# Will this change to a Trainium2 kernel pass its check?

The kernel runs 3 model parts in a row (gpt2xl, stablelm, starcoder3) on the 8 cores of one Trainium2 chip. It is written with Tile and Bass and kept as a source tree under src/, which a build step joins into one file. The check builds it, runs it in the instruction-level simulator with the race detector on, and compares the outputs with a reference. The source before the change passes.

## The change

~~~diff
--- a/src/gpt2xl/attention.py
+++ b/src/gpt2xl/attention.py
@@ -22,7 +22,7 @@
     turned = cx.arena.bank("tr", [128, u.j + 1, 128], BF16)
     for b in range(u.j + 1):
         mm.transpose(cx, turned[:, b, :], u.p[:, 128 * b : 128 * b + 128])
-    u.pt = cx.arena.tile("pt", [128, u.j + 1, 128], BF16, u.at % 3)
+    u.pt = cx.arena.tile("pt", [128, u.j + 1, 128], BF16, u.at % 2)
     evac.copy(cx, u.pt, turned)
 def values(cx, st, u):
     if u.h == 0:
--- a/src/gpt2xl/head24.py
+++ b/src/gpt2xl/head24.py
@@ -8,8 +8,10 @@
     cx.nc.gpsimd.memset(st.q24[64:128], 0.0)
     st.k24 = cx.arena.tile("k24", [128, 768], BF16)
     cx.nc.gpsimd.memset(st.k24[64:128], 0.0)
-    st.keys24 = cx.arena.tile("keys24", [96, 768], F32)
-    cx.nc.gpsimd.iota(st.keys24, [[16, 8], [128, 6], [1, 16]], base=0, channel_multiplier=0, allow_small_or_imprecise_dtypes=True)
+    keys = cx.arena.tile("keys24", [96, 768], F32)
+    cx.nc.gpsimd.iota(keys, [[16, 8], [128, 6], [1, 16]], base=0, channel_multiplier=0, allow_small_or_imprecise_dtypes=True)
+    st.mask24 = cx.arena.tile("mask24", [96, 768], BF16)
+    cx.nc.vector.tensor_scalar(st.mask24, keys, st.tok24, MASKED, ALU.is_gt, ALU.mult)
 def project(cx, st):
     w = st.w24
     acc = cx.arena.bank("acc", [96, 2, 64], F32)
@@ -20,8 +22,6 @@
     acc = cx.arena.bank("acc", [64, 96], F32)
     mm.accumulate(cx, acc, [(w[k][:, 0, :], st.hTo[:, k, :]) for k, _ in KP])
     qkv.scaled(cx, st.q24[0:64], acc, cx.vec("q24")[0:64])
-    st.mask24 = cx.arena.tile("mask24", [96, 768], BF16)
-    cx.nc.vector.tensor_scalar(st.mask24, st.keys24, st.tok24, MASKED, ALU.is_gt, ALU.mult)
     yield
 def attend(cx, st):
     nc, ident, kv = cx.nc, cx.consts.ident, cx.ex.boxes["kv24"]
--- a/src/gpt2xl/ln1.py
+++ b/src/gpt2xl/ln1.py
@@ -8,7 +8,7 @@
             t = st.x[j] = cx.arena.tile("xo", [96, D], BF16)
             cx.stream.load(t, [(t[OWN * i : OWN * i + OWN], x[cx.own(128 * i, OWN, OWN), :]) for i in range(TILES)], queues)
         else:
-            t = st.x[j] = cx.arena.tile("x", [128, D], BF16, j)
+            t = st.x[j] = cx.arena.tile("x", [128, D], BF16, j % 5)
             cx.stream.load(t, [(t, x[128 * j : 128 * j + 128, :])], queues)
 def start(cx, st):
     st.hT = cx.arena.tile("hT", [128, 13, 768], BF16)
@@ -22,7 +22,7 @@
     st.stats |= {j: (box[:, j, 0:1], box[:, j, 1:2]) for j in range(TILES)}
 def normalize(cx, st, js):
     for j in js:
-        n = st.n[j] = cx.arena.tile("no" if j == "own" else "n", list(st.x[j].shape), BF16, 0 if j == "own" else j % 4)
+        n = st.n[j] = cx.arena.tile("no" if j == "own" else "n", list(st.x[j].shape), BF16, 0 if j == "own" else j % 3)
         norms.normalize(cx, n, st.x[j], *st.stats[j], act=j in (1, 3, 5))
         yield
 def columns(cx, st, js, ring):
--- a/src/gpt2xl/plan.py
+++ b/src/gpt2xl/plan.py
@@ -3,29 +3,29 @@
 from src.common.context import BF16, F32
 from src.common.stream import Weights
 from src.gpt2xl.config import CHUNKS, D, FF_LOCAL, FF_OWN, LAST_HEAD, QKV, own_span, span
-LN2_PHASES = {"A": ("attn", "attn"), "B": ("ob", "mlpA")}
+LN2_PHASES = {"A": ("qkv", "qkv"), "B": ("ob", "dn")}
 REGIONS = [
-    Region("x", 3200, "ln1", "qkv", 6), Region("n", 3200, "ln1", "qkv", 4), Region("xo", 3200, "ln1", "qkv"), Region("no", 3200, "ln1", "qkv"),
+    Region("x", 3200, "ln1", "qkv", 5), Region("n", 3200, "ln1", "qkv", 3), Region("xo", 3200, "ln1", "qkv"), Region("no", 3200, "ln1", "qkv"),
     Region("hT", 19968, "ln1", "qkv"), Region("hTo", 2496, "ln1", "qkv"), Region("xbT", 4992, "ln1", "ob"),
     Region("w3", 14976, "ln1", "qkv"), Region("w2", 3328, "ln1", "qkv"), Region("w24", 4992, "ln1", "qkv"), Region("wo", 41600, "ln1", "ob"),
-    Region("wup", 19968, "ln1", "mlpB"), Region("wupL", 6656, "ln1", "mlpA"),
+    Region("wup", 19968, "ln1", "mlpB"), Region("wupL", 6656, "ln1", "dn"),
     Region("wdn", 19200, "attn", "l3c"), Region("wdnL", 6400, "attn", "l3c"),
     Region("qk", 1536, "ln1", "attn", 5), Region("v", 2304, "ln1", "attn"),
-    Region("p", 1536, "qkv", "attn", 3), Region("pt", 1536, "qkv", "attn", 3), Region("mixr", 384, "qkv", "attn", 2),
+    Region("p", 1536, "qkv", "attn", 3), Region("pt", 1536, "qkv", "attn", 2), Region("mixr", 384, "qkv", "attn", 2),
     Region("small", 32, "ln1", "l3c", 9),
-    Region("p24", 1536, "attn", "attn"), Region("pt24", 1536, "attn", "attn"),
+    Region("p24", 1536, "qkv", "qkv"), Region("pt24", 1536, "qkv", "qkv"),
     Region("kvr", 256, "qkv", "attn"), Region("q24", 192, "ln1", "attn"), Region("k24", 1536, "ln1", "attn"),
-    Region("mask24", 1536, "qkv", "attn"), Region("keys24", 3072, "ln1", "qkv"), Region("tok24", 4, "ln1", "qkv"),
-    Region("mixT", 2496, "ln1", "ob"), Region("h2o", 2496, "attn", "mlpA"),
-    Region("hidA", 3072, "mlpA", "mlpA"), Region("hidB", 6144, "mlpB", "l3c"), Region("hidL", 384, "attn", "l3c"),
-    Region("part", 4096, "mlpA", "l3c", 2), Region("xd", 4992, "attn", "l3c"),
-    Region("y0T", 2496, "mlpA", "l3c"), Region("y0r", 3200, "mlpA", "l3c"), Region("y0rB", 3200, "l3b", "l3c", 2),
+    Region("mask24", 1536, "ln1", "qkv"), Region("keys24", 3072, "ln1", "ln1"), Region("tok24", 4, "ln1", "ln1"),
+    Region("mixT", 2496, "ln1", "ob"), Region("h2o", 2496, "qkv", "dn"),
+    Region("hidA", 3072, "attn", "dn"), Region("hidB", 6144, "mlpB", "l3c"), Region("hidL", 384, "qkv", "l3c"),
+    Region("part", 4096, "dn", "l3c", 2), Region("xd", 4992, "qkv", "l3c"),
+    Region("y0T", 2496, "dn", "l3c"), Region("y0r", 3200, "dn", "l3c"), Region("y0rB", 3200, "l3b", "l3c", 2),
     Region("bv", 384, "ln1", "qkv"), Region("bkv", 256, "ln1", "qkv"),
     *(Region("ln2" + c + s, n * own_span(c)[1] * 13, *LN2_PHASES[c]) for c in CHUNKS for s, n in (("_x", 4), ("_t", 4), ("_sq", 2))),
     *(Region("ln2" + c + s, 4 * own_span(c)[1], *LN2_PHASES[c]) for c in CHUNKS for s in ("_mean", "_rstd", "_bits")),
 ]
-BOXES = {"stats1": ([128, 6, 2], "ln1", "qkv", F32), "kv24": ([96, 8, 128], "ln1", "attn"), "mix": ([128, 8, QKV], "ln1", "ob"), "h2A": ([128, 8, 13, 32], "ln1", "mlpA")}
-MIDDLE_BOXES = {"stats2": ([128, 2, 2], "ob", "l2n", F32), "h2B": ([128, 8, 13, 64], "ob", "mlpB"), **{f"part{j}": ([128, D], "ob", "mlpA") for j in (0, 1)},
+BOXES = {"stats1": ([128, 6, 2], "ln1", "qkv", F32), "kv24": ([96, 8, 128], "ln1", "attn"), "mix": ([128, 8, QKV], "ln1", "ob"), "h2A": ([128, 8, 13, 32], "ln1", "attn")}
+MIDDLE_BOXES = {"stats2": ([128, 2, 2], "ob", "l2n", F32), "h2B": ([128, 8, 13, 64], "ob", "mlpB"), **{f"part{j}": ([128, D], "ob", "dn") for j in (0, 1)},
                 "y0_0": ([128, D], "ob", "l3a"), "y0_1": ([128, D], "ob", "l2n")}
 LATE_BOXES = {f"part{j}": ([128, D], "l3a", "l3c") for j in range(2, 6)}
 PUSHES, MIDDLE_PUSHES, LATE_PUSHES = 1 + 1 + 6 + 1, 1 + 2 + 2 + 1, 8
--- a/src/schedule.py
+++ b/src/schedule.py
@@ -11,7 +11,7 @@
 from src.stablelm import down as down2, gate_up, norm as norm2, output as output2, plan as plan2
 from src.stablelm.config import D as D2
 from src.starcoder3 import cache, mix, norm as norm3, oproj as oproj3, plan as plan3, qkv as qkv3, scores
-PHASES = ["ln1", "qkv", "attn", "ob", "mlpA", "mlpB", "l2n", "l2a", "l2b", "l3a", "l3b", "l3c"]
+PHASES = ["ln1", "qkv", "attn", "ob", "dn", "mlpB", "l2n", "l2a", "l2b", "l3a", "l3b", "l3c"]
 RINGS = {"acc": [(0, 1), (1, 1)], "tr": [(2, 1)], "mix": [(3, 1)], "wide": [(4, 2), (6, 2)], "half": [(4, 1), (6, 1)],
          "quad": [(4, 1), (5, 1), (6, 1), (7, 1)], "odd": [(5, 1), (7, 1)], "triple": [(4, 3)], "pair": [(0, 2)]}
 BOXES2 = plan2.BOXES | plan3.EARLY_BOXES
@@ -56,11 +56,12 @@
         gathered1 = nc.dram_tensor("y1_gathered", [2, 128, D2], BF16)
         cx.ex.open(tiles(cx, plan.MIDDLE_BOXES), plan.MIDDLE_PUSHES)
         st.y0 = {j: cx.ex.boxes[f"y0_{j}"] if j < 2 else gathered[j - 2] for j in range(6)}
+        st.y0T = cx.arena.tile("y0T", [128, 13, 96], BF16)
+        run_stages(oproj.chunk(cx, st, "B"))
+        weave(chain(mlp_down.tile(cx, st, "A", 0), mlp_down.tile(cx, st, "A", 1)), ln2.chunk(cx, st, "B"))
+        run_stages(mlp_up.local(cx, st, "B"), mlp_down.finish(cx, st, "A", (0, 1)))
         plan2.down_loads(cx, st2)
-        weave(mlp_up.chunk(cx, st, "A"), (ln2.chunk(cx, st, "B"), 2))
-        st.y0T = cx.arena.tile("y0T", [128, 13, 96], BF16)
-        run_stages(mlp_down.tile(cx, st, "A", 0), mlp_down.tile(cx, st, "A", 1), mlp_up.local(cx, st, "B"))
-        weave(mlp_up.chunk(cx, st, "B"), mlp_down.finish(cx, st, "A", (0, 1)))
+        run_stages(mlp_up.chunk(cx, st, "B"))
         plan3.query_loads(cx, st3, after=st.y0[1])
         plan3.value_loads(cx, st3)
         cx.ex.open(tiles(cx, BOXES2), plan2.PUSHES + plan3.EARLY_PUSHES)
@@ -78,29 +79,27 @@
     ln1.statistics(cx, st)
     cx.vec.turn(cx, vectors[0])
     run_stages(ln1.normalize(cx, st, a), ln1.columns(cx, st, a, "quad"), qkv.third_head(cx, st))
-    weave(qkv.chunk(cx, st, a), (chain(ln1.normalize(cx, st, b), ln1.columns(cx, st, b, "odd")), 2))
-    second = chain(ln1.normalize(cx, st, c), ln1.columns(cx, st, c, "odd"), ln1.normalize(cx, st, ("own",)), ln1.columns(cx, st, "own", "odd"))
+    weave(qkv.chunk(cx, st, a), (chain(ln1.normalize(cx, st, ("own", *b)), ln1.columns(cx, st, "own", "odd"), ln1.columns(cx, st, b, "odd")), 2))
+    second = chain(head24.project(cx, st), ln1.normalize(cx, st, c), ln1.columns(cx, st, c, "odd"), ln1.residual(cx, st))
     weave(qkv.chunk(cx, st, b), (attention.tiles(cx, st, a), 2), (second, 2))
-    weave(qkv.chunk(cx, st, c), chain(head24.project(cx, st), ln1.residual(cx, st)), (attention.tiles(cx, st, b), 2))
-    plan.down_loads(cx, st)
-    plan2.gate_up_loads(cx, st2, (0, 1, 2, 3))
-    plan3.key_value_loads(cx, st3)
     for v in vectors[1:]:
         cx.vec.turn(cx, v)
     ln2.start(cx, st)
     mlp_up.start(cx, st)
-    weave(attention.tiles(cx, st, c), chain(head24.attend(cx, st), oproj.chunk(cx, st, "A")))
-    norm = ln2.chunk(cx, st, "A")
-    steps(norm, 3)
-    weave(norm, oproj.chunk(cx, st, "B"))
+    to_norm = chain(head24.attend(cx, st), oproj.chunk(cx, st, "A"), ln2.chunk(cx, st, "A"))
+    weave(qkv.chunk(cx, st, c), (attention.tiles(cx, st, b), 2), (to_norm, 2))
+    plan.down_loads(cx, st)
+    plan2.gate_up_loads(cx, st2, (0, 1, 2, 3))
+    plan3.key_value_loads(cx, st3)
     run_stages(mlp_up.local(cx, st, "A"))
+    weave(mlp_up.chunk(cx, st, "A"), (attention.tiles(cx, st, c), 2))
 def third_layer(cx, st, st2, st3):
     weave(norm3.run(cx, st3, st.y0[0]), mlp_down.tile(cx, st, "B", 2))
     run_stages(qkv3.run(cx, st3))
-    weave(norm3.residual(cx, st3), mlp_down.tile(cx, st, "B", 3))
-    weave(chain(scores.queries(cx, st3), scores.new_keys(cx, st3), scores.run(cx, st3)), mlp_down.tile(cx, st, "B", 4))
-    weave(mix.run(cx, st3), mlp_down.tile(cx, st, "B", 5))
-    run_stages(mlp_down.finish(cx, st, "B", (2, 3)), output2.run(cx, st2, st.rows["A"]), mlp_down.finish(cx, st, "B", (4, 5)))
+    run_stages(norm3.residual(cx, st3), output2.run(cx, st2, st.rows["A"]), mlp_down.tile(cx, st, "B", 3))
+    weave(chain(scores.queries(cx, st3), scores.new_keys(cx, st3), scores.run(cx, st3)), chain(mlp_down.tile(cx, st, "B", 4), mlp_down.tile(cx, st, "B", 5)))
+    weave(mix.run(cx, st3), mlp_down.finish(cx, st, "B", (2, 3)))
+    run_stages(mlp_down.finish(cx, st, "B", (4, 5)))
     run_stages(mix.columns(cx, st3), oproj3.run(cx, st3))
 def tiles(cx, boxes):
     return {n: cx.arena.tile("box_" + n, s, *(t or [BF16])) for n, (s, _, _, *t) in boxes.items()}
--- a/src/stablelm/plan.py
+++ b/src/stablelm/plan.py
@@ -5,7 +5,7 @@
 EIGHT = ("core_a", "core_b", "hbm")
 SHARDS = {"stablelm_w_gate": (None, EIGHT), "stablelm_w_up": (None, EIGHT), "stablelm_w_down": (EIGHT, None)}
 REGIONS = [
-    Region("wgu", 16 * WIDTH * 2, "attn", "l2a"), Region("wdn2", 6 * D * 2, "mlpA", "l2b"),
+    Region("wgu", 16 * WIDTH * 2, "attn", "l2a"), Region("wdn2", 6 * D * 2, "mlpB", "l2b"),
     Region("n2", 3200, "l2n", "l2n", 2), Region("h2T", 16 * 192 * 2, "l2n", "l2a"),
     Region("silu", 768, "l2a", "l2a", 2), Region("hid2", 6 * 256 * 2, "l2a", "l2b"),
     Region("y1T", 1024, "l3b", "l3c"), Region("y1r", 4096, "l3b", "l3c"),
~~~

## Review

No result has been seen yet; the change moves phases, tile lifetimes, slots and the order of stages. Which files make up src, and where is the arena that places the tiles?

~~~text
$ wc -l src/*
    1 src/NAME
  206 src/build.py
   67 src/common/arena.py
   57 src/common/consts.py
   13 src/common/context.py
   27 src/common/down.py
   19 src/common/evac.py
   25 src/common/exchange.py
    8 src/common/mm.py
   89 src/common/norms.py
    7 src/common/softmax.py
   47 src/common/stream.py
   22 src/common/weave.py
   48 src/gpt2xl/attention.py
   23 src/gpt2xl/config.py
   53 src/gpt2xl/head24.py
   44 src/gpt2xl/ln1.py
   18 src/gpt2xl/ln2.py
   29 src/gpt2xl/mlp_down.py
   24 src/gpt2xl/mlp_up.py
   28 src/gpt2xl/oproj.py
   66 src/gpt2xl/plan.py
   40 src/gpt2xl/qkv.py
    7 src/main.py
  111 src/schedule.py
   15 src/stablelm/config.py
   11 src/stablelm/down.py
   22 src/stablelm/gate_up.py
   14 src/stablelm/norm.py
   20 src/stablelm/output.py
   31 src/stablelm/plan.py
   13 src/starcoder3/cache.py
    8 src/starcoder3/config.py
   42 src/starcoder3/mix.py
   27 src/starcoder3/norm.py
   22 src/starcoder3/oproj.py
   47 src/starcoder3/plan.py
   32 src/starcoder3/qkv.py
   41 src/starcoder3/scores.py
 1424 total
~~~

The listing showed 39 files with the arena in src/common/arena.py, 67 lines. How does the arena place regions, rings and slots, and what does it refuse?

~~~text
$ cat -n src/common/arena.py | sed -n '1,67p'
1	import random
2	from dataclasses import dataclass
3	PARTITION_BYTES = 212_480
4	BANK_BYTES = 2048
5	@dataclass(frozen=True)
6	class Region:
7	    name: str
8	    bytes: int
9	    first: str
10	    last: str
11	    slots: int = 1
12	    @property
13	    def span(self):
14	        return -(-self.bytes // 32) * 32 * self.slots
15	def place(regions, live, rank):
16	    placed, offsets, top = [], {}, 0
17	    for r in sorted(regions, key=rank):
18	        a, b = live[r.name]
19	        at = 0
20	        for lo, hi, first, last in placed:
21	            if first <= b and a <= last and lo < at + r.span:
22	                at = max(at, hi)
23	        offsets[r.name] = at
24	        top = max(top, at + r.span)
25	        placed.append((at, at + r.span, a, b))
26	        placed.sort()
27	    return offsets, top
28	def fit(regions, phases, tries=400):
29	    live = {r.name: (phases.index(r.first), phases.index(r.last)) for r in regions}
30	    best = None
31	    for seed in range(tries):
32	        shake = random.Random(seed)
33	        weight = {r.name: r.span * (1 + (seed > 0) * shake.uniform(-0.6, 0.6)) for r in regions}
34	        offsets, top = place(regions, live, lambda r: (-weight[r.name], r.name))
35	        if best is None or top < best[1]:
36	            best = offsets, top
37	        if top <= PARTITION_BYTES:
38	            return best
39	    raise AssertionError(f"SBUF plan needs {best[1]} bytes per partition")
40	class Arena:
41	    def __init__(self, tc, stack, regions, phases, rings):
42	        self.regions = {r.name: r for r in regions}
43	        self.offsets, self.top = fit(regions, phases)
44	        self.sbuf = stack.enter_context(tc.sbuf_pool(name="arena", bufs=1))
45	        self.psum = stack.enter_context(tc.psum_pool(name="banks", bufs=1))
46	        self.rings, self.turn, self.made = rings, dict.fromkeys(rings, 0), 0
47	    def tile(self, name, shape, dtype, slot=0, at=0):
48	        r = self.regions[name]
49	        size = dtype_bytes(dtype)
50	        for n in shape[1:]:
51	            size *= n
52	        assert at + size <= r.bytes and slot < r.slots, (name, shape, at + size, r.bytes)
53	        self.made += 1
54	        where = self.offsets[name] + slot * (r.span // r.slots) + at
55	        return self.sbuf.tile(list(shape), dtype, offset=where, name=f"{name}_{self.made}", tag=f"{name}_{self.made}")
56	    def bank(self, ring, shape, dtype):
57	        runs = self.rings[ring]
58	        first, count = runs[self.turn[ring] % len(runs)]
59	        self.turn[ring] += 1
60	        size = dtype_bytes(dtype)
61	        for n in shape[1:]:
62	            size *= n
63	        assert size <= count * BANK_BYTES, (ring, shape)
64	        self.made += 1
65	        return self.psum.tile(list(shape), dtype, offset=first * BANK_BYTES, name=f"{ring}_{self.made}", tag=f"{ring}_{self.made}")
66	def dtype_bytes(dtype):
67	    return 4 if "32" in str(dtype) else 2
~~~

The order of stages is in src/schedule.py, 111 lines. In which order do the stages run before the change, and where is the phase turned?

~~~text
$ cat -n src/schedule.py | sed -n '1,80p'
1	from contextlib import ExitStack
2	from types import SimpleNamespace
3	from src.common.arena import Arena, Region, dtype_bytes
4	from src.common.consts import Consts, Vectors
5	from src.common.context import BF16, Context
6	from src.common.exchange import Exchange
7	from src.common.stream import Stream
8	from src.common.weave import by_hand, chain, run as run_stages, steps, weave
9	from src.gpt2xl import attention, head24, ln1, ln2, mlp_down, mlp_up, oproj, plan, qkv
10	from src.gpt2xl.config import D, STEPS
11	from src.stablelm import down as down2, gate_up, norm as norm2, output as output2, plan as plan2
12	from src.stablelm.config import D as D2
13	from src.starcoder3 import cache, mix, norm as norm3, oproj as oproj3, plan as plan3, qkv as qkv3, scores
14	PHASES = ["ln1", "qkv", "attn", "ob", "mlpA", "mlpB", "l2n", "l2a", "l2b", "l3a", "l3b", "l3c"]
15	RINGS = {"acc": [(0, 1), (1, 1)], "tr": [(2, 1)], "mix": [(3, 1)], "wide": [(4, 2), (6, 2)], "half": [(4, 1), (6, 1)],
16	         "quad": [(4, 1), (5, 1), (6, 1), (7, 1)], "odd": [(5, 1), (7, 1)], "triple": [(4, 3)], "pair": [(0, 2)]}
17	BOXES2 = plan2.BOXES | plan3.EARLY_BOXES
18	BOXES3 = plan.LATE_BOXES | plan3.BOXES
19	ALL_BOXES = plan.BOXES | plan.MIDDLE_BOXES | BOXES2 | BOXES3
20	COMMON = [
21	    Region("ones", 256, "ln1", "l3c"), Region("ident", 256, "ln1", "l3c"), Region("causal", 256, "ln1", "attn"),
22	    Region("stack16", 32, "ln1", "l3c"), Region("stack8", 32, "ln1", "l3c"), *(Region(f"vec{i}", 256, "ln1", "l3c") for i in range(4)), *(Region(f"vec{i}_rows", 128, "ln1", "qkv") for i in range(4)),
23	    *(Region("ln_" + n, b, "ln1", "mlpB", 4) for n, b in (("stats", 128), ("mv", 8), ("bits", 4), ("var", 4), ("low", 4))),
24	]
25	def run(tc, ins, outs):
26	    cx = Context(tc, ins, outs)
27	    cx.core, cx.parts, cx.lows = tc.nc.partition_id(), 0, 0
28	    with ExitStack() as stack:
29	        boxes = [Region("box_" + n, shape_bytes(s, *t), a, b) for n, (s, a, b, *t) in ALL_BOXES.items()]
30	        cx.arena = Arena(tc, stack, COMMON + plan.REGIONS + plan2.REGIONS + plan3.REGIONS + boxes, PHASES, RINGS)
31	        cx.stream = Stream(cx)
32	        layers(cx)
33	def layers(cx):
34	    nc = cx.nc
35	    st, st2, st3 = SimpleNamespace(x={}, x2={}, hid={}, sums={}, mix={}, rows={}), SimpleNamespace(wgu=[], parts=[]), SimpleNamespace()
36	    ln1.load(cx, st, ("own",), ("sync", "scalar"))
37	    ln1.load(cx, st, (0, 1))
38	    cx.consts, cx.vec = Consts(cx), Vectors()
39	    vectors = [cx.vec.load(cx, "vec0", plan.early_vectors(cx), "scalar")]
40	    plan.small_loads(cx, st)
41	    plan.qkv_loads(cx, st)
42	    ln1.load(cx, st, (2, 3, 4, 5))
43	    plan.last_head_loads(cx, st)
44	    plan.o_loads(cx, st)
45	    plan.up_loads(cx, st)
46	    vectors += [cx.vec.load(cx, f"vec{i + 1}", v(cx), "sync") for i, v in enumerate((plan.late_vectors, plan2.vectors, plan3.vectors))]
47	    ln1.start(cx, st)
48	    cx.ex = Exchange(cx)
49	    cx.ex.open(tiles(cx, plan.BOXES), plan.PUSHES)
50	    qkv.start(cx, st)
51	    oproj.start(cx, st)
52	    head24.start(cx, st)
53	    with by_hand(cx):
54	        first_half(cx, st, st2, st3, vectors)
55	        gathered = nc.dram_tensor("y0_gathered", [4, 128, D], BF16)
56	        gathered1 = nc.dram_tensor("y1_gathered", [2, 128, D2], BF16)
57	        cx.ex.open(tiles(cx, plan.MIDDLE_BOXES), plan.MIDDLE_PUSHES)
58	        st.y0 = {j: cx.ex.boxes[f"y0_{j}"] if j < 2 else gathered[j - 2] for j in range(6)}
59	        plan2.down_loads(cx, st2)
60	        weave(mlp_up.chunk(cx, st, "A"), (ln2.chunk(cx, st, "B"), 2))
61	        st.y0T = cx.arena.tile("y0T", [128, 13, 96], BF16)
62	        run_stages(mlp_down.tile(cx, st, "A", 0), mlp_down.tile(cx, st, "A", 1), mlp_up.local(cx, st, "B"))
63	        weave(mlp_up.chunk(cx, st, "B"), mlp_down.finish(cx, st, "A", (0, 1)))
64	        plan3.query_loads(cx, st3, after=st.y0[1])
65	        plan3.value_loads(cx, st3)
66	        cx.ex.open(tiles(cx, BOXES2), plan2.PUSHES + plan3.EARLY_PUSHES)
67	        run_stages(norm2.run(cx, st2, st.y0), gate_up.run(cx, st2))
68	        plan3.key_loads(cx, st3)
69	        qkv3.rotation(cx, st3)
70	        cache.start(cx, st3)
71	        run_stages(down2.run(cx, st2, ("spec16", "spec8")), cache.run(cx, st3))
72	        plan3.o_loads(cx, st3, after=cx.ex.boxes["spec8"])
73	        cx.ex.open(tiles(cx, BOXES3) | {"y0_rest": gathered[:], "y1_gathered": gathered1[:]}, plan.LATE_PUSHES + plan2.LATE_PUSHES + plan3.PUSHES)
74	        third_layer(cx, st, st2, st3)
75	    cx.ex.close()
76	def first_half(cx, st, st2, st3, vectors):
77	    a, b, c = STEPS
78	    ln1.statistics(cx, st)
79	    cx.vec.turn(cx, vectors[0])
80	    run_stages(ln1.normalize(cx, st, a), ln1.columns(cx, st, a, "quad"), qkv.third_head(cx, st))
~~~

arena.py shows that offsets come from the regions' phase intervals and sizes, with a seeded weighting of the order of placement, and that the arena hands the offset to the pool; schedule.py shows that PHASES is a list of names, with no turn of the phase at run time in lines 1 to 80. What do the weave and by_hand helpers do to the order of stages and the scheduler?

~~~text
$ cat -n src/common/weave.py | sed -n '1,22p'
1	from concourse import mybir
2	ORDERED = {mybir.EngineType.PE, mybir.EngineType.Activation, mybir.EngineType.DVE}
3	def by_hand(cx):
4	    return cx.tc.manual_schedule(engines=ORDERED)
5	def chain(*stages):
6	    for s in stages:
7	        yield from s
8	def steps(stage, n):
9	    for _ in range(n):
10	        next(stage)
11	def run(*stages):
12	    for s in stages:
13	        for _ in s:
14	            pass
15	def weave(*stages):
16	    live = [s if isinstance(s, tuple) else (s, 1) for s in stages]
17	    while live:
18	        for s in list(live):
19	            for _ in range(s[1]):
20	                if next(s[0], live) is live:
21	                    live.remove(s)
22	                    break
~~~

Weaving interleaves emission order. Another file that the change touches is src/gpt2xl/attention.py, whose pt slot goes from three to two. Which tiles does it hold across yields, and who writes st.mix?

~~~text
$ cat -n src/gpt2xl/attention.py | sed -n '1,48p'
1	from src.common import evac, mm, softmax
2	from src.common.context import ALU, BF16, F32
3	from src.gpt2xl import qkv
4	from src.gpt2xl.config import HEAD, HEADS_OWN, OWN, QKV, mix_place
5	class Unit:
6	    def __init__(self, j, h, at):
7	        self.j, self.h, self.at, self.n = j, h, at, 128 * (j + 1)
8	def scores(cx, st, u):
9	    q, k = qkv.head(st, u.h)
10	    rows = slice(128 * u.j, 128 * u.j + 128)
11	    u.s = cx.arena.bank("wide" if u.n > 512 else "half", [128, u.n], F32)
12	    for lo in range(0, u.n, 512):
13	        hi = min(lo + 512, u.n)
14	        cx.nc.tensor.matmul(u.s[:, lo:hi], q[:, rows], k[:, lo:hi], start=True, stop=True)
15	    cx.nc.tensor.matmul(u.s[:, u.n - 128 :], cx.consts.ident, cx.consts.causal, start=False, stop=True, skip_group_check=True)
16	    if u.h == 0:
17	        st.sums[u.j] = cx.arena.tile("small", [128, HEADS_OWN], F32, u.j % 2)
18	    u.p = cx.arena.tile("p", [128, u.n], BF16, u.at % 3)
19	    low = cx.arena.tile("small", [128, 1], F32, 2 + u.at % 3)
20	    softmax.exponentials(cx, u.p, st.sums[u.j][:, u.h : u.h + 1], u.s, 1.0, low)
21	def turn(cx, st, u):
22	    turned = cx.arena.bank("tr", [128, u.j + 1, 128], BF16)
23	    for b in range(u.j + 1):
24	        mm.transpose(cx, turned[:, b, :], u.p[:, 128 * b : 128 * b + 128])
25	    u.pt = cx.arena.tile("pt", [128, u.j + 1, 128], BF16, u.at % 3)
26	    evac.copy(cx, u.pt, turned)
27	def values(cx, st, u):
28	    if u.h == 0:
29	        st.mix[u.j] = cx.arena.bank("mix", [128, HEADS_OWN, HEAD], F32)
30	    cols = slice(HEAD * u.h, HEAD * u.h + HEAD)
31	    mm.accumulate(cx, st.mix[u.j][:, u.h, :], [(u.pt[:, b, :], st.v[:, b, cols]) for b in range(u.j + 1)])
32	    if u.h == HEADS_OWN - 1:
33	        inv = cx.arena.tile("small", [128, HEADS_OWN], F32, 5 + u.j % 2)
34	        cx.nc.vector.reciprocal(inv, st.sums[u.j])
35	        out = cx.arena.tile("mixr", [128, HEADS_OWN, HEAD], BF16, u.j % 2)
36	        cx.nc.vector.tensor_tensor(out, st.mix[u.j], inv.unsqueeze(2).to_broadcast([128, HEADS_OWN, HEAD]), ALU.mult)
37	        box = cx.ex.boxes["mix"][mix_place(u.j) : mix_place(u.j) + OWN]
38	        cx.ex.scatter_side(box, out.rearrange("p h e -> p (h e)"))
39	def tiles(cx, st, js):
40	    units = [Unit(j, h, HEADS_OWN * j + h) for j in js for h in range(HEADS_OWN)]
41	    for i in range(len(units) + 3):
42	        if i < len(units):
43	            scores(cx, st, units[i])
44	        if 2 <= i < len(units) + 2:
45	            turn(cx, st, units[i - 2])
46	        if i >= 3:
47	            values(cx, st, units[i - 3])
48	        yield
~~~

The mask in src/gpt2xl/head24.py moves to the start of the kernel. What does head24 read, push and hold, and where is st.tok24 used?

~~~text
$ cat -n src/gpt2xl/head24.py | sed -n '1,53p'
1	from src.common import evac, mm, softmax
2	from src.common.consts import MASKED
3	from src.common.context import ALU, BF16, F32
4	from src.gpt2xl import qkv
5	from src.gpt2xl.config import KP
6	def start(cx, st):
7	    st.q24 = cx.arena.tile("q24", [128, 96], BF16)
8	    cx.nc.gpsimd.memset(st.q24[64:128], 0.0)
9	    st.k24 = cx.arena.tile("k24", [128, 768], BF16)
10	    cx.nc.gpsimd.memset(st.k24[64:128], 0.0)
11	    st.keys24 = cx.arena.tile("keys24", [96, 768], F32)
12	    cx.nc.gpsimd.iota(st.keys24, [[16, 8], [128, 6], [1, 16]], base=0, channel_multiplier=0, allow_small_or_imprecise_dtypes=True)
13	def project(cx, st):
14	    w = st.w24
15	    acc = cx.arena.bank("acc", [96, 2, 64], F32)
16	    mm.accumulate(cx, acc, [(st.hTo[:, k, :], w[k][:, 1:3, :]) for k, _ in KP])
17	    rows = cx.arena.tile("kvr", [96, 2, 64], BF16)
18	    cx.nc.vector.tensor_tensor(rows, acc, st.bkv, ALU.add)
19	    cx.ex.gather_side(cx.ex.boxes["kv24"], rows.rearrange("p i c -> p (i c)"))
20	    acc = cx.arena.bank("acc", [64, 96], F32)
21	    mm.accumulate(cx, acc, [(w[k][:, 0, :], st.hTo[:, k, :]) for k, _ in KP])
22	    qkv.scaled(cx, st.q24[0:64], acc, cx.vec("q24")[0:64])
23	    st.mask24 = cx.arena.tile("mask24", [96, 768], BF16)
24	    cx.nc.vector.tensor_scalar(st.mask24, st.keys24, st.tok24, MASKED, ALU.is_gt, ALU.mult)
25	    yield
26	def attend(cx, st):
27	    nc, ident, kv = cx.nc, cx.consts.ident, cx.ex.boxes["kv24"]
28	    keys = st.k24
29	    turned = cx.arena.bank("tr", [64, 8, 96], BF16)
30	    for r in range(8):
31	        mm.transpose(cx, turned[:, r, :], kv[:, r, 0:64])
32	    evac.copy(cx, keys[0:64], turned.rearrange("e r t -> e (r t)"))
33	    yield
34	    s = cx.arena.bank("pair", [96, 768], F32)
35	    for lo, hi in ((0, 512), (512, 768)):
36	        nc.tensor.matmul(s[:, lo:hi], st.q24, keys[:, lo:hi], start=True, stop=False)
37	        nc.tensor.matmul(s[:, lo:hi], ident[:96, :96], st.mask24[:, lo:hi], start=False, stop=True)
38	    p = cx.arena.tile("p24", [96, 768], BF16)
39	    sums, low = (cx.arena.tile("small", [96, 1], F32, i) for i in (7, 8))
40	    softmax.exponentials(cx, p, sums, s, 1.0, low)
41	    nc.vector.reciprocal(sums, sums)
42	    nc.vector.tensor_scalar_mul(p, p, sums)
43	    yield
44	    pt = cx.arena.tile("pt24", [96, 8, 96], BF16)
45	    turned = cx.arena.bank("tr", [96, 8, 96], BF16)
46	    for r in range(8):
47	        mm.transpose(cx, turned[:, r, :], p[:, 96 * r : 96 * r + 96])
48	    evac.copy(cx, pt, turned)
49	    yield
50	    mix = cx.arena.bank("acc", [64, 96], F32)
51	    mm.accumulate(cx, mix, [(kv[:, r, 64:128], pt[:, r, :]) for r in range(8)])
52	    evac.copy(cx, st.mixT[0:64, 12, :], mix)
53	    yield
~~~

weave.py lines 15 to 22 interleave stages by emission; attention.py lines 45 to 47 emit turn for unit i-2 before values of i-3. Which query tiles belong to steps a, b, c and to chunks A and B, in config.py?

~~~text
$ cat -n src/gpt2xl/config.py | sed -n '1,23p'
1	from src.common.context import ktiles
2	TOKENS, D, HEAD, FF = 768, 1600, 64, 6400
3	HEADS_OWN, OWN = 3, 16
4	QKV = HEADS_OWN * HEAD
5	LAST_HEAD = 24 * HEAD
6	FF_OWN, FF_LOCAL = 768, 256
7	TILES = TOKENS // 128
8	STEPS = ((0, 1), (2, 3), (4, 5))
9	CHUNKS = {"A": (0, 1), "B": (2, 3, 4, 5)}
10	EPS = 1e-5
11	KT = ktiles(D)
12	KP = [(k, 128) for k in range(13)]
13	ROW_CHUNKS = [(400 * i, 400 * i + 400) for i in range(4)]
14	PIECES = [[(first, rows, 0)] for _, first, rows in KT]
15	DOWN_CUT = 400
16	def span(chunk):
17	    js = CHUNKS[chunk]
18	    return 128 * js[0], 128 * len(js)
19	def own_span(chunk):
20	    js = CHUNKS[chunk]
21	    return OWN * js[0], OWN * len(js)
22	def mix_place(j):
23	    return OWN * j if j < 2 else 64 + OWN * (j - 2)
~~~

head24.py was seen to take bank pair in line 34 and to use it up to line 40. How does oproj.py use banks, the mix box and mixT, and across which yields?

~~~text
$ cat -n src/gpt2xl/oproj.py | sed -n '1,28p'
1	from src.common import evac, mm
2	from src.common.context import ALU, BF16, F32
3	from src.gpt2xl.config import KP, KT, mix_place, own_span
4	def start(cx, st):
5	    st.mixT = cx.arena.tile("mixT", [128, 13, 96], BF16)
6	    cx.nc.gpsimd.memset(st.mixT[64:128, 12, :], 0.0)
7	def split_rows(op, *aps):
8	    op(*(a[:, 0:12] for a in aps))
9	    op(*(a[0:64, 12:13] for a in aps))
10	def chunk(cx, st, name):
11	    nc, (o, n) = cx.nc, own_span(name)
12	    own = slice(o, o + n)
13	    base = mix_place(o // 16)
14	    rows = cx.ex.boxes["mix"][base : base + n].rearrange("p r c -> p (r c)")
15	    turned = cx.arena.bank("tr", [128, 12, n], BF16)
16	    for k in range(12):
17	        mm.transpose(cx, turned[:, k, :], rows[:, 128 * k : 128 * k + 128])
18	    evac.copy(cx, st.mixT[:, 0:12, own], turned)
19	    yield
20	    y = cx.arena.bank("acc" if n == 32 else "wide", [128, 13, n], F32)
21	    for m, first, width in KT:
22	        mm.accumulate(cx, y[:width, m, :], [(st.wo[k][:, first : first + width], st.mixT[:, k, own]) for k, _ in KP])
23	        if m % 3 == 2:
24	            yield
25	    x = st.x2[name] = cx.arena.tile("ln2" + name + "_x", [128, 13, n], F32)
26	    nc.vector.memset(x[64:128, 12:13, :], 0.0)
27	    split_rows(lambda a, b, c: nc.vector.tensor_tensor(a, b, c, ALU.add), x, y, st.xbT[:, :, own])
28	    yield
~~~

Three weaves contain the qkv chunks: the lines for a and c are new, and the line for b stays with another content of second. Which banks, tiles and yields does src/gpt2xl/qkv.py have?

~~~text
$ cat -n src/gpt2xl/qkv.py | sed -n '1,40p'
1	from src.common import evac, mm
2	from src.common.context import ALU, BF16, F32
3	from src.gpt2xl.config import KP, QKV
4	def start(cx, st):
5	    nc = cx.nc
6	    st.q01, st.q2, *st.k = (cx.arena.tile("qk", [128, 768], BF16, i) for i in range(5))
7	    for t, rows in ((st.q2, slice(64, 128)), (st.k[0], slice(64, 128)), (st.k[1], slice(0, 64)), (st.k[2], slice(64, 128))):
8	        nc.gpsimd.memset(t[rows], 0.0)
9	    st.v = cx.arena.tile("v", [128, 6, QKV], BF16)
10	    st.w2 = cx.arena.tile("w2", [128, 13, 128], BF16)
11	def third_head(cx, st):
12	    for lo, w in zip((0, 6), st.w3.tiles):
13	        n = w.shape[1]
14	        cx.nc.vector.tensor_copy(st.w2[:, lo : lo + n].rearrange("p k (i e) -> p k i e", i=2), w[:, :, 0:2, 128:192])
15	    yield
16	def scaled(cx, out, in_, bias):
17	    cx.nc.vector.tensor_scalar(out, in_, bias, 0.125, ALU.add, ALU.mult)
18	def chunk(cx, st, js):
19	    first, count = 128 * js[0], 128 * len(js)
20	    cols, w, v = slice(first, first + count), st.w3, cx.vec
21	    lhs = {"q01": lambda k: w[k][:, 0, 0:128], "k01": lambda k: w[k][:, 1, 0:128], "q2": lambda k: st.w2[:, k, :]}
22	    for m, at in lhs.items():
23	        acc = cx.arena.bank("acc", [128, count], F32)
24	        mm.accumulate(cx, acc, [(at(k), st.hT[:, k, cols]) for k, _ in KP])
25	        if m == "q01":
26	            scaled(cx, st.q01[:, cols], acc, v("q01"))
27	        elif m == "k01":
28	            for h, rows in enumerate((slice(0, 64), slice(64, 128))):
29	                evac.shift(cx, st.k[h][rows, cols], acc[rows], v("k01")[rows], act=True)
30	        else:
31	            scaled(cx, st.q2[0:64, cols], acc[0:64], v("q2")[0:64])
32	            evac.shift(cx, st.k[2][0:64, cols], acc[64:128], v("q2")[64:128], act=True)
33	        yield
34	    for j in js:
35	        acc = cx.arena.bank("acc", [128, QKV], F32)
36	        mm.accumulate(cx, acc, [(st.hT[:, k, 128 * j : 128 * j + 128], w[k][:, 2, :]) for k, _ in KP])
37	        cx.nc.vector.tensor_tensor(st.v[:, j, :], acc, st.bv, ALU.add)
38	        yield
39	def head(st, h):
40	    return (st.q2 if h == 2 else st.q01), st.k[h]
~~~

oproj.py line 20 keeps acc tile y over the yields of line 24, and qkv.py line 35 takes acc too; this bank is an open hazard. Where do the docs state how overlapping tiles wait for release or deadlock?

~~~text
$ grep -rnE '(deadlock|release|overlap)' docs
(library or docs, not printed)
~~~

The hits do not yet give the full rule, but docs/trainium-docs/programming-models/02-tile.md lines 46 to 65 describe tiles placed by offset and what their first write waits for. Does an older tile used after a newer tile's first write count as an error, a cycle or neither?

~~~text
$ cat -n docs/trainium-docs/programming-models/02-tile.md | sed -n '34,94p'
(library or docs, not printed)
~~~

Line 48 of 02-tile.md answers a part: before a tile placed by offset is first written, every tile that was written before it on the same bytes must have had its last use. Line 62 adds that the compile stops with a deadlock if a single instruction has its input in one tile and its output in a different tile that shares those bytes. What happens when the written order that manual_schedule gives to its engines cannot satisfy a wait?

~~~text
$ cat -n docs/trainium-docs/programming-models/02-tile.md | sed -n '180,222p'
(library or docs, not printed)
~~~

Line 206 of 02-tile.md answers it for one case: where an instruction waits for a pool slot whose release can come only from an instruction written after it on its own engine, compilation ends with a detected deadlock. The weave of qkv.chunk(c) with to_norm leaves PE waiting on its own later matmuls. The placement itself stays unrun. Does the check stop there?

## Verdict

1. The change weaves qkv.chunk(c), one step a round, with attention b and to_norm, two steps a round each. Before, oproj.chunk A was woven with attention c, which takes no acc bank (attention.py lines 11, 22, 29).
2. acc has two banks in turn (schedule.py line 15). head24.attend has four yields, so oproj starts in round 3: transposes, then acc tile y with m 0 to 2 (oproj.py lines 20 to 24). y has 13 m steps (oproj.py line 20) and stays live to line 27.
3. In round 4 qkv.py line 35 takes the other acc bank for j=4, then y gets m 3 to 8. In round 5 line 35 takes the bank of y for j=5, before m 9 to 12 of y and its addition are emitted.
4. by_hand fixes the order of PE. By line 48 of 02-tile.md the first write of the tile for j=5 waits for the last use of y, the addition of oproj.py line 27. That addition needs y matmuls that stand behind the matmuls for j=5 on PE, so neither can go first. Line 206 names a detected deadlock for the direct case, a slot that only a later instruction of the same engine frees.
5. pt with two slots is closed: values of unit i-4 are emitted one step of attention.tiles before turn of i-2 (attention.py lines 44 to 47).
6. x and n slots, the memory placement, remote boxes, queues and the third layer remain open and weigh less. The deadlock decides.

Forecast: deadlock.

## The check

~~~text
tile_stack_gpt2xl_stablelm_starcoder3.py: 37 modules, 1255 lines
E   concourse.bass_interp.DeadlockException: Deadlock detected!
E   Tile wgu_207_1404 (needed by I-3932, InstRemoteWaitInc from src/common/stream.py:13) is waiting for a slot of tag 'wgu_207' (without tag= or offset=, a tile's tag is its name) of pool 'arena' (bufs=1); live tiles on the bytes of that tag's free slots: w3_13_169, w3_14_176.
E   Tile wq3_306_2308 (needed by I-3967, InstRemoteWaitInc from src/common/stream.py:13) is waiting for a slot of tag 'wq3_306' (without tag= or offset=, a tile's tag is its name) of pool 'arena' (bufs=1); live tiles on the bytes of that tag's free slots: wo_20_218.
E   Tile wq3_307_2314 (needed by I-3972, InstRemoteWaitInc from src/common/stream.py:13) is waiting for a slot of tag 'wq3_307' (without tag= or offset=, a tile's tag is its name) of pool 'arena' (bufs=1); live tiles on the bytes of that tag's free slots: wo_20_218, wo_21_226.
E   Tile v3_308_2320 (needed by I-3977, InstRemoteWaitInc from src/common/stream.py:13) is waiting for a slot of tag 'v3_308' (without tag= or offset=, a tile's tag is its name) of pool 'arena' (bufs=1); live tiles on the bytes of that tag's free slots: wo_21_226, wo_22_234.
E   Tile v3_309_2321 (needed by I-3982, InstRemoteWaitInc from src/common/stream.py:13) is waiting for a slot of tag 'v3_309' (without tag= or offset=, a tile's tag is its name) of pool 'arena' (bufs=1); live tiles on the bytes of that tag's free slots: wo_22_234.
E   Tile v3_310_2322 (needed by I-3987, InstRemoteWaitInc from src/common/stream.py:13) is waiting for a slot of tag 'v3_310' (without tag= or offset=, a tile's tag is its name) of pool 'arena' (bufs=1); live tiles on the bytes of that tag's free slots: wo_22_234.
E   Tile v3_311_2323 (needed by I-3992, InstRemoteWaitInc from src/common/stream.py:13) is waiting for a slot of tag 'v3_311' (without tag= or offset=, a tile's tag is its name) of pool 'arena' (bufs=1); live tiles on the bytes of that tag's free slots: wo_22_234, wo_23_242.
E   Tile v3_312_2324 (needed by I-3997, InstRemoteWaitInc from src/common/stream.py:13) is waiting for a slot of tag 'v3_312' (without tag= or offset=, a tile's tag is its name) of pool 'arena' (bufs=1); live tiles on the bytes of that tag's free slots: wo_23_242.
E   Tile v3_313_2325 (needed by I-4002, InstRemoteWaitInc from src/common/stream.py:13) is waiting for a slot of tag 'v3_313' (without tag= or offset=, a tile's tag is its name) of pool 'arena' (bufs=1); live tiles on the bytes of that tag's free slots: wo_23_242.
E   Tile wgu_208_1412 (needed by I-3937, InstRemoteWaitInc from src/common/stream.py:13) is waiting for a slot of tag 'wgu_208' (without tag= or offset=, a tile's tag is its name) of pool 'arena' (bufs=1); live tiles on the bytes of that tag's free slots: hT_30_312, w3_14_176.
E   Tile wgu_209_1420 (needed by I-3942, InstRemoteWaitInc from src/common/stream.py:13) is waiting for a slot of tag 'wgu_209' (without tag= or offset=, a tile's tag is its name) of pool 'arena' (bufs=1); live tiles on the bytes of that tag's free slots: hT_30_312.
E   Tile acc_191_1227 (needed by I-1228, InstMatmult from src/common/mm.py:4) is waiting for a slot of tag 'acc_191' (without tag= or offset=, a tile's tag is its name) of pool 'banks' (bufs=1); live tiles on the bytes of that tag's free slots: acc_184_1071.
E   If tiles on the same bytes must be live at the same time, give one of them other bytes, for example with offset= or a larger ring window.
Core 0 deadlocked waiting for tile slot wgu_207_1404 (space=SB, bytes=1507328, tag=Some("wgu_207_arena_102")) in I-3932
Core 0 deadlocked waiting for tile slot wq3_306_2308 (space=SB, bytes=1179648, tag=Some("wq3_306_arena_102")) in I-3967
Core 0 deadlocked waiting for tile slot wq3_307_2314 (space=SB, bytes=1179648, tag=Some("wq3_307_arena_102")) in I-3972
Core 0 deadlocked waiting for tile slot v3_308_2320 (space=SB, bytes=360448, tag=Some("v3_308_arena_102")) in I-3977
Core 0 deadlocked waiting for tile slot v3_309_2321 (space=SB, bytes=360448, tag=Some("v3_309_arena_102")) in I-3982
Core 0 deadlocked waiting for tile slot v3_310_2322 (space=SB, bytes=360448, tag=Some("v3_310_arena_102")) in I-3987
Core 0 deadlocked waiting for tile slot v3_311_2323 (space=SB, bytes=360448, tag=Some("v3_311_arena_102")) in I-3992
Core 0 deadlocked waiting for tile slot v3_312_2324 (space=SB, bytes=360448, tag=Some("v3_312_arena_102")) in I-3997
Core 0 deadlocked waiting for tile slot v3_313_2325 (space=SB, bytes=360448, tag=Some("v3_313_arena_102")) in I-4002
Core 0 deadlocked waiting for tile slot wgu_208_1412 (space=SB, bytes=1507328, tag=Some("wgu_208_arena_102")) in I-3937
Core 0 deadlocked waiting for tile slot wgu_209_1420 (space=SB, bytes=1507328, tag=Some("wgu_209_arena_102")) in I-3942
Core 0 deadlocked waiting for tile slot acc_191_1227 (space=PSUM, bytes=262144, tag=Some("acc_191_banks_105")) in I-1228
(cores stuck: [0]; every core's waits and its program are in check.log)
1 failed
~~~

## Finding the cause

The output shows acc_191 for a matmul of mm.py line 4 waiting on acc_184, as forecast in kind. Does any other file of src/gpt2xl take acc, odd or half?

~~~text
$ grep -rnE 'bank\(|"odd"|"half"|"quad"|"pair"' src/gpt2xl
src/gpt2xl/head24.py:17:    acc = cx.arena.bank("acc", [96, 2, 64], F32)
src/gpt2xl/head24.py:22:    acc = cx.arena.bank("acc", [64, 96], F32)
src/gpt2xl/head24.py:29:    turned = cx.arena.bank("tr", [64, 8, 96], BF16)
src/gpt2xl/head24.py:34:    s = cx.arena.bank("pair", [96, 768], F32)
src/gpt2xl/head24.py:45:    turned = cx.arena.bank("tr", [96, 8, 96], BF16)
src/gpt2xl/head24.py:50:    mix = cx.arena.bank("acc", [64, 96], F32)
src/gpt2xl/attention.py:11:    u.s = cx.arena.bank("wide" if u.n > 512 else "half", [128, u.n], F32)
src/gpt2xl/attention.py:22:    turned = cx.arena.bank("tr", [128, u.j + 1, 128], BF16)
src/gpt2xl/attention.py:29:        st.mix[u.j] = cx.arena.bank("mix", [128, HEADS_OWN, HEAD], F32)
src/gpt2xl/mlp_down.py:15:    y = cx.arena.bank("acc" if n <= 32 else "wide", [128, 13, n], F32)
src/gpt2xl/mlp_up.py:12:        acc = cx.arena.bank("acc", [128, 8, n], F32)
src/gpt2xl/mlp_up.py:21:        acc = cx.arena.bank("acc", [128, n], F32)
src/gpt2xl/qkv.py:23:        acc = cx.arena.bank("acc", [128, count], F32)
src/gpt2xl/qkv.py:35:        acc = cx.arena.bank("acc", [128, QKV], F32)
src/gpt2xl/ln1.py:39:        turned = cx.arena.bank("acc", [128, 7, 96], BF16)
src/gpt2xl/oproj.py:15:    turned = cx.arena.bank("tr", [128, 12, n], BF16)
src/gpt2xl/oproj.py:20:    y = cx.arena.bank("acc" if n == 32 else "wide", [128, 13, n], F32)
~~~

The banks inside src/common/down.py bear on the weave of mlp_down.tile with ln2 B. Does its acc tile stay live over a yield?

~~~text
$ cat -n src/common/down.py | sed -n '1,27p'
1	from src.common import evac, mm
2	from src.common.context import BF16, F32
3	def new_part(cx, width):
4	    cx.parts += 1
5	    return cx.arena.tile("part", [128, width], BF16, cx.parts % 2)
6	def partial_rows(cx, part, hid, kt, weights, width, cut):
7	    for lo in range(0, width, cut):
8	        acc = cx.arena.bank("acc", [128, cut], F32)
9	        mm.accumulate(cx, acc, [(hid(k, r), weights[k][:r, lo : lo + cut]) for k, _, r in kt])
10	        evac.copy(cx, part[:, lo : lo + cut], acc)
11	        yield
12	def sum_in_columns(cx, out, first, boxes, stacks, columns):
13	    nc = cx.nc
14	    for m, col, n in columns:
15	        for i, (lhsT, rhs, rows) in enumerate(first(m)):
16	            nc.tensor.matmul(out[rows, m, :], lhsT, rhs, start=i == 0 or rows.start > 0, stop=True, skip_group_check=True)
17	        for i, ((box, at), stack) in enumerate(zip(boxes, stacks)):
18	            cols = slice(at, at + stack.shape[1])
19	            nc.tensor.matmul(out[:n, m, cols], box[:, col : col + n], stack, start=False, stop=True, skip_group_check=True)
20	def columns_to_rows(cx, out, x, columns):
21	    n = x.shape[2]
22	    turned = cx.arena.bank("wide", [n, out.shape[1]], BF16)
23	    for m, col, rows in columns:
24	        mm.transpose(cx, turned[:, col : col + rows], x[:rows, m, :])
25	    half = out.shape[1] // 2
26	    evac.copy(cx, out[:, :half], turned[:, :half], act=True)
27	    evac.copy(cx, out[:, half:], turned[:, half:], act=False)
~~~

The next question is the weave of mlp_up.chunk A with attention c. Which bank does src/gpt2xl/mlp_up.py hold, and over which yields?

~~~text
$ cat -n src/gpt2xl/mlp_up.py | sed -n '1,24p'
1	from src.common import mm
2	from src.common.context import ACT, BF16, F32
3	from src.gpt2xl import ln2
4	from src.gpt2xl.config import KP, OWN, own_span, span
5	def start(cx, st):
6	    st.hidL = cx.arena.tile("hidL", [128, 2, 96], BF16)
7	def chunk(cx, st, name):
8	    count, n = span(name)[1], own_span(name)[1]
9	    box = cx.ex.boxes["h2" + name]
10	    st.hid[name] = cx.arena.tile("hid" + name, [128, 6, count], BF16)
11	    for m in range(6):
12	        acc = cx.arena.bank("acc", [128, 8, n], F32)
13	        mm.accumulate(cx, acc, [(st.wup[k][:, 128 * m : 128 * m + 128], box[:, :, k, :]) for k, _ in KP])
14	        out = st.hid[name][:, m, :].rearrange("p (j r a) -> p r j a", r=8, a=OWN)
15	        cx.nc.scalar.activation(out, acc.rearrange("p r (j a) -> p r j a", a=OWN), ACT.Gelu_apprx_tanh, bias=cx.vec("b_up", m))
16	        yield
17	def local(cx, st, name):
18	    o, n = own_span(name)
19	    h = ln2.own(st, name)
20	    for m in range(2):
21	        acc = cx.arena.bank("acc", [128, n], F32)
22	        mm.accumulate(cx, acc, [(st.wupL[k][:, 128 * m : 128 * m + 128], h[:, k, :]) for k, _ in KP])
23	        cx.nc.scalar.activation(st.hidL[:, m, o : o + n], acc, ACT.Gelu_apprx_tanh, bias=cx.vec("b_upL", m))
24	        yield
~~~

The changed third layer and middle stages call src/gpt2xl/mlp_down.py. Which tiles does it write, push and hold, and in which order?

~~~text
$ cat -n src/gpt2xl/mlp_down.py | sed -n '1,29p'
1	from src.common import down, norms
2	from src.common.context import ALU, BF16, F32, ktiles
3	from src.gpt2xl.config import CHUNKS, D, DOWN_CUT, FF_OWN, KT, OWN, own_span
4	from src.gpt2xl.oproj import split_rows
5	from src.stablelm import config as stablelm
6	def tile(cx, st, name, j):
7	    at = 128 * (j - CHUNKS[name][0])
8	    hid = st.hid[name]
9	    part = down.new_part(cx, D)
10	    yield from down.partial_rows(cx, part, lambda k, r: hid[:r, k, at : at + 128], ktiles(FF_OWN), st.wdn, D, DOWN_CUT)
11	    cx.ex.scatter_rows(cx.ex.boxes[f"part{j}"], part)
12	def finish(cx, st, name, js):
13	    nc, o, n = cx.nc, OWN * js[0], OWN * len(js)
14	    own = slice(o, o + n)
15	    y = cx.arena.bank("acc" if n <= 32 else "wide", [128, 13, n], F32)
16	    local = lambda m: [(st.wdnL[i][:, 128 * m : 128 * m + w], st.hidL[:, i, own], slice(0, w)) for i in range(2) for w in [KT[m][2]]]
17	    boxes = [(cx.ex.boxes[f"part{j}"], OWN * i) for i, j in enumerate(js)]
18	    down.sum_in_columns(cx, y, local, boxes, [cx.consts.stack16] * len(js), KT)
19	    split_rows(lambda a, b, c: nc.vector.tensor_tensor(a, b, c, ALU.add), st.y0T[:, :, own], y, st.xd[:, :, own])
20	    yield
21	    rows = st.rows[name] = cx.arena.tile("y0r" if name == "A" else "y0rB", [n, D], BF16, 0 if name == "A" else js[0] // 2 - 1)
22	    down.columns_to_rows(cx, rows, st.y0T[:, :, own], KT)
23	    for i, j in enumerate(js):
24	        box = st.y0[j]
25	        cx.ex.gather_rows(box, rows[OWN * i : OWN * i + OWN])
26	        cx.nc.sync.dma_start(cx.outs[0][128 * j : 128 * j + 128, :], box)
27	    if name == "A":
28	        norms.share_row_stats(cx, rows, stablelm.ROW_CHUNKS, stablelm.EPS, cx.ex.boxes["stats2"], 1)
29	    yield
~~~

down.py, mlp_up.py and mlp_down.py emit all uses of each acc bank before a yield, so oproj.py holds it alone among those seen. Does src/starcoder3/mix.py, now woven with mlp_down.finish, hold a wide bank over a yield?

~~~text
$ cat -n src/starcoder3/mix.py | sed -n '1,42p'
1	from src.common import evac, mm
2	from src.common.context import BF16, F32
3	from src.starcoder3.config import BLOCKS, GROUP, HEAD, OWN_COLS, PAIRS, PAST, ROUNDS, SEQS, TOKENS
4	def run(cx, st):
5	    mix = cx.arena.bank("mix", [128, PAIRS, GROUP], F32)
6	    for n, pairs in enumerate(ROUNDS):
7	        p, rows = st.p[n], 32 * len(pairs)
8	        turned = cx.arena.bank("wide", [128, BLOCKS, rows], BF16)
9	        for b in range(BLOCKS):
10	            mm.transpose(cx, turned[:, b], p[:, 128 * b : 128 * b + 128])
11	        pt = cx.arena.tile("pt3", [128, BLOCKS, rows], BF16, n)
12	        evac.copy(cx, pt, turned)
13	        last = cx.arena.bank("tr", [1, rows], BF16)
14	        mm.transpose(cx, last, p[:, PAST : PAST + 1])
15	        ptl = cx.arena.tile("ptl", [1, rows], BF16, n)
16	        evac.copy(cx, ptl, last)
17	        yield
18	        for at, i in enumerate(pairs):
19	            cols = slice(32 * at, 32 * at + GROUP)
20	            v_new = cx.ex.boxes["kv3"][:, i // 2, 1, 4 * (i % 2) : 4 * (i % 2) + 4, :].rearrange("u r c -> u (r c)")
21	            mm.accumulate(cx, mix[:, i], [(st.v[i][:, b], pt[:, b, cols]) for b in range(BLOCKS)] + [(v_new, ptl[:, cols])])
22	    yield
23	    mixT = cx.arena.tile("mix3", [128, 3, PAIRS, 4], BF16)
24	    evac.copy(cx, mixT, mix.rearrange("e i (h r) -> e h i r", h=3))
25	    turned = cx.arena.bank("tr", [24, 3, HEAD], BF16)
26	    for h in range(3):
27	        mm.transpose(cx, turned[:, h], mixT[:, h].rearrange("e i r -> e (i r)"))
28	    rows = cx.arena.tile("mix3r", [24, OWN_COLS], BF16)
29	    evac.copy(cx, rows, turned.rearrange("t h e -> t (h e)"))
30	    cx.ex.gather_side(cx.ex.boxes["m3"], rows)
31	    yield
32	def columns(cx, st):
33	    box = cx.ex.boxes["m3"]
34	    turned = cx.arena.bank("tr", [128, 3, 8, 24], BF16)
35	    for h in range(3):
36	        for s in range(8):
37	            mm.transpose(cx, turned[:, h, s], box[:, s, HEAD * h : HEAD * h + HEAD])
38	    st.mT = cx.arena.tile("m3T", [128, 3, 8, TOKENS], BF16)
39	    for h in range(3):
40	        out = st.mT[:, h].rearrange("e r (s t) -> e s t r", t=SEQS)
41	        evac.copy(cx, out, turned[:, h].rearrange("e s (t r) -> e s t r", t=SEQS))
42	    yield
~~~

Banks 4 to 7 belong to several rings. Is odd taken only in schedule.py?

~~~text
$ grep -rnE '"odd"|"half"|ring' src
src/schedule.py:15:RINGS = {"acc": [(0, 1), (1, 1)], "tr": [(2, 1)], "mix": [(3, 1)], "wide": [(4, 2), (6, 2)], "half": [(4, 1), (6, 1)],
src/schedule.py:16:         "quad": [(4, 1), (5, 1), (6, 1), (7, 1)], "odd": [(5, 1), (7, 1)], "triple": [(4, 3)], "pair": [(0, 2)]}
src/schedule.py:82:    weave(qkv.chunk(cx, st, a), (chain(ln1.normalize(cx, st, ("own", *b)), ln1.columns(cx, st, "own", "odd"), ln1.columns(cx, st, b, "odd")), 2))
src/schedule.py:83:    second = chain(head24.project(cx, st), ln1.normalize(cx, st, c), ln1.columns(cx, st, c, "odd"), ln1.residual(cx, st))
src/common/arena.py:41:    def __init__(self, tc, stack, regions, phases, rings):
src/common/arena.py:46:        self.rings, self.turn, self.made = rings, dict.fromkeys(rings, 0), 0
src/common/arena.py:56:    def bank(self, ring, shape, dtype):
src/common/arena.py:57:        runs = self.rings[ring]
src/common/arena.py:58:        first, count = runs[self.turn[ring] % len(runs)]
src/common/arena.py:59:        self.turn[ring] += 1
src/common/arena.py:63:        assert size <= count * BANK_BYTES, (ring, shape)
src/common/arena.py:65:        return self.psum.tile(list(shape), dtype, offset=first * BANK_BYTES, name=f"{ring}_{self.made}", tag=f"{ring}_{self.made}")
src/common/stream.py:7:        self.ring = [cx.tc.alloc_semaphore(f"stream{i}") for i in range(RING)]
src/common/stream.py:9:        sem = self.ring[self.loads % RING]
src/common/norms.py:34:def rows_to_columns(cx, out, tiles, pieces, gain, bias, ring, reuse=()):
src/common/norms.py:41:        turned = cx.arena.bank(ring, [128, len(ks), tokens], BF16)
src/build.py:6:module's names by string (globals(), getattr on a module), assignments to another module's names.
src/gpt2xl/attention.py:11:    u.s = cx.arena.bank("wide" if u.n > 512 else "half", [128, u.n], F32)
src/gpt2xl/ln1.py:28:def columns(cx, st, js, ring):
src/gpt2xl/ln1.py:31:        yield from norms.rows_to_columns(cx, st.hTo, [(st.n["own"], 0)], PIECES, gain, bias, ring)
src/gpt2xl/ln1.py:35:        yield from norms.rows_to_columns(cx, st.hT[:, :, first : first + 128 * len(js)], tiles, PIECES, gain, bias, ring)
~~~

mix.py lines 8 to 17 emit every use of a wide bank before the yield, and the grep shows odd named in schedule.py lines 82 and 83 as a ring choice. Does putting y of chunk A on bank 5 or 7 remove the cycle?

The last tile in the message, acc_191, is needed by a matmul of src/common/mm.py line 4 and waits for acc_184. By the order of emission acc_184 is likely y of oproj.chunk A: oproj.py line 20 takes an acc bank and keeps it over the yields of line 24. The new weave of qkv.chunk(c) with to_norm in src/schedule.py emits y in round 3, the v product of j=4 in round 4 on the other acc bank, and the v product of j=5 in round 5 on y's bank, before m 9 to 12 of y. PE issues in written order, so it waits for its own later matmuls. The wgu, wq3 and v3 waits name tiles such as w3, hT and wo, whose last readers likely stand behind that stop.

~~~diff
--- a/src/gpt2xl/oproj.py
+++ b/src/gpt2xl/oproj.py
@@ -17,7 +17,7 @@
         mm.transpose(cx, turned[:, k, :], rows[:, 128 * k : 128 * k + 128])
     evac.copy(cx, st.mixT[:, 0:12, own], turned)
     yield
-    y = cx.arena.bank("acc" if n == 32 else "wide", [128, 13, n], F32)
+    y = cx.arena.bank("odd" if n == 32 else "wide", [128, 13, n], F32)
     for m, first, width in KT:
         mm.accumulate(cx, y[:width, m, :], [(st.wo[k][:, first : first + width], st.mixT[:, k, own]) for k, _ in KP])
         if m % 3 == 2:
~~~

The cycle should go: y of chunk A takes 1664 of 2048 bytes in bank 5 or 7, while attention b, with at most 512 columns, takes half banks 4 and 6. The build should finish and the check likely passes; the later orders were read only in part.

~~~text
tile_stack_gpt2xl_stablelm_starcoder3.py: 37 modules, 1255 lines
Relative error of output 0 in the simulator: 3.837e-03
Relative error of output 1 in the simulator: 5.463e-03
Relative error of output 2 in the simulator: 6.047e-03
1 passed
~~~

## Why

In src/schedule.py the change weaves qkv.chunk(c) with to_norm, which contains oproj.chunk A. That chunk kept its PSUM tile y in an acc bank over the yields of src/gpt2xl/oproj.py line 24. The acc ring has two banks, so by the count of rounds the v product for j=5 (src/gpt2xl/qkv.py line 35) took y's bank before y's last matmuls were emitted, while PE kept the written order. The build stopped with acc_191 waiting for acc_184; that acc_184 is y is inferred. With only y of chunk A moved to the odd ring, the check passed. The wgu, wq3 and v3 waits went with that edit and are not isolated.

Here, keeping y over yields failed where a woven stage took its bank before its last matmuls, and passed where the woven stages left that bank alone.

Read before the verdict: src/common/arena.py:1-67, src/schedule.py:1-80, src/common/weave.py:1-22, src/gpt2xl/attention.py:1-48, src/gpt2xl/head24.py:1-53, src/gpt2xl/config.py:1-23, src/gpt2xl/oproj.py:1-28, src/gpt2xl/qkv.py:1-40, docs/trainium-docs/programming-models/02-tile.md:34-94, docs/trainium-docs/programming-models/02-tile.md:180-222.
